# Will this change to a Trainium2 kernel pass its check?

The kernel runs 3 model parts in a row (tinystar, lstm, stablelm) on the 8 cores of one Trainium2 chip. It is written with Tile and Bass and kept as a source tree under src/, which a build step joins into one file. The check builds it, runs it in the instruction-level simulator with the race detector on, and compares the outputs with a reference. The source before the change passes.

## The change

~~~diff
--- a/src/tinystar/load.py
+++ b/src/tinystar/load.py
@@ -27,18 +27,16 @@
     for h, name in enumerate(("b_o", "b_down")):
         load(p.rows[l][0:1, h * D:(h + 1) * D], ins["tinystar_" + name][l:l + 1, :])
     s.done(lane, p.rows[l], p.other16[l])
-def first_columns(s, arena, c, p, l, bank, lane):
+def first_columns(s, arena, c, p, l, bank):
     nc = s.lanes.nc
     n = HEADS + 1
     ps = arena.bank16(bank)[:, 0:n]
-    s.pe.wait(lane, lane.n)
     k = s.pe.mark(nc.tensor.transpose(ps, p.vrows[l][:], c.ident[0:n, 0:n]))
     s.done(s.pe, p.vrows[l])
-    s.dve.wait(lane, lane.n)
     s.dve.mark(nc.vector.tensor_copy(p.vec[l][:, 0:G_M], p.vec16[l][:]))
     s.dve.wait(s.pe, k)
     s.dve.mark(nc.vector.tensor_scalar(p.vec[l][:, B_Q:B_KV], ps[:, 0:HEADS], SCALE, None, Alu.mult))
-    s.dve.mark(nc.vector.tensor_copy(p.vec[l][:, B_KV:B_KV + 1], ps[:, HEADS:n]))
+    s.give(bank, s.dve, s.dve.mark(nc.vector.tensor_copy(p.vec[l][:, B_KV:B_KV + 1], ps[:, HEADS:n])))
     s.done(s.dve, p.vec[l], p.vec16[l])
 def other_columns(s, p, l):
     s.dve.mark(s.lanes.nc.vector.tensor_copy(p.vec[l][:, G_M:B_Q], p.other16[l][:]))
@@ -49,7 +47,7 @@
     down = ins["tinystar_w_down"][l, :, :].rearrange("(b p k) n -> b p k n", p=P, k=KT)
     w_o = ins["tinystar_w_o"][l, :, :].rearrange("(u k e) n -> u e k n", u=2, e=E)
     run = RUN if l else LONG
-    loads = [p.slots.load(view("tinystar_w_q"), run), p.slots.halves(w_o[0], w_o[1], run)]
+    loads = [p.slots.load(view("tinystar_w_q")), p.slots.halves(w_o[0], w_o[1], run)]
     return loads + [p.slots.load(up[:, :, b * D:(b + 1) * D], run) for b in range(BLOCKS)] + [p.slots.load(down[b], run) for b in range(BLOCKS)]
 def loads(ins, p, l):
     return [key_value_weights(ins, p, l), *blocks(ins, p, l)]
--- a/src/tinystar/project.py
+++ b/src/tinystar/project.py
@@ -2,6 +2,7 @@
 from src.common.order import Section
 from src.common.types import P, Act, Alu
 from src.common.warm import warm
+from src.tinystar import load
 from src.tinystar.config import B_A, B_KV, B_Q, E, G_A, KT, PARTS, PER, ROWS, SCALE
 Q_BANKS = (4, 5, 1, 2, 3, 6)
 def round_off(s, p):
@@ -10,14 +11,18 @@
     s.dve.mark(s.lanes.nc.vector.tensor_tensor(low[:], p.x32[:], high[:], Alu.subtract))
     s.done(s.act, high, p.x32)
     s.done(s.dve, *p.x, p.x32)
-def normed(s, arena, c, p, l, gain, bias, x):
+def normed(s, arena, c, p, l, gain, bias, x, columns=None):
     vec = p.vec[l]
     ready = max(norm.centre(s, p.xn[:, part], x[:, part], p) for part in PARTS)
-    tiles = []
-    for h, (lane, ks) in enumerate(((s.dve, range(4)), (s.act, range(4, KT)))):
+    tiles, halves = [], ((s.dve, range(4)), (s.act, range(4, KT)))
+    ends = [norm.turn(s, c, 6 + h, arena.bank16(6 + h), [p.xn[:, k::KT] for k in ks], ready) for h, (_, ks) in enumerate(halves)]
+    if columns:
+        columns()
+        s.dve.wait_self()
+        s.act.wait(s.dve, s.dve.n)
+    for h, (lane, ks) in enumerate(halves):
         ps = arena.bank16(6 + h)
-        n = norm.turn(s, c, 6 + h, ps, [p.xn[:, k::KT] for k in ks], ready)
-        lane.wait(s.pe, n)
+        lane.wait(s.pe, ends[h])
         for i, k in enumerate(ks):
             out = norm.scale(s, lane, p.ht[:, k, :], ps[:, i * P:(i + 1) * P], vec[:, gain + k:gain + k + 1], vec[:, bias + k:bias + k + 1])
             tiles.append((lane, out))
@@ -59,7 +64,8 @@
     norm.power(lanes, c, p)
     with Section(lanes, f"project{l}") as s:
         x = p.x32 if l else p.tokens
-        tiles = normed(s, arena, c, p, l, G_A, B_A, x)
+        columns = None if l else lambda: load.first_columns(s, arena, c, p, 0, 4)
+        tiles = normed(s, arena, c, p, l, G_A, B_A, x, columns)
         s.done(s.dve, p.mv, p.xn, x)
         keys_values(s, arena, p, l, tiles)
         s.done(s.pe, p.xn, c.ident)
--- a/src/tinystar/start.py
+++ b/src/tinystar/start.py
@@ -40,9 +40,7 @@
         s.done(s.pe, p.qt)
         norm.stats(s, [p.tokens[:, part] for part in PARTS], p, EPS)
         s.done(s.dve, p.tokens)
-        load.first_columns(s, arena, c, p, 0, 4, vectors)
-        s.done(s.pe, arena.pairs[2], c.ident)
-        s.done(s.dve, arena.pairs[2])
+        s.done(s.pe, c.ident)
         load.other_vectors(s, ins, p, 0, others)
         load.first_vectors(s, ins, p, 1, others)
         load.other_vectors(s, ins, p, 1, others)
@@ -55,9 +53,7 @@
     with Section(lanes, "vectors") as s:
         load.other_columns(s, p, 0)
         load.other_columns(s, p, 1)
-        load.first_columns(s, arena, c, p, 1, 5, Arrived())
+        load.first_columns(s, arena, c, p, 1, 5)
         s.done(s.pe, arena.pairs[2], c.ident)
         s.done(s.dve, arena.pairs[2])
-class Arrived:
-    n = 0
 
~~~

## Review

The diff moves layer 0's first_columns from start.py into normed of project.py, drops its waits on the vector loads, and adds a give on the bank. The question for this look is how src/tinystar/project.py orders normed, keys_values and the sections around them before the change.

~~~text
$ cat -n src/tinystar/project.py | sed -n '1,80p'
1	from src.common import moves, norm
2	from src.common.order import Section
3	from src.common.types import P, Act, Alu
4	from src.common.warm import warm
5	from src.tinystar.config import B_A, B_KV, B_Q, E, G_A, KT, PARTS, PER, ROWS, SCALE
6	Q_BANKS = (4, 5, 1, 2, 3, 6)
7	def round_off(s, p):
8	    high, low = p.x
9	    s.dve.wait(s.act, moves.copy(s, s.act, high[:], p.x32[:]))
10	    s.dve.mark(s.lanes.nc.vector.tensor_tensor(low[:], p.x32[:], high[:], Alu.subtract))
11	    s.done(s.act, high, p.x32)
12	    s.done(s.dve, *p.x, p.x32)
13	def normed(s, arena, c, p, l, gain, bias, x):
14	    vec = p.vec[l]
15	    ready = max(norm.centre(s, p.xn[:, part], x[:, part], p) for part in PARTS)
16	    tiles = []
17	    for h, (lane, ks) in enumerate(((s.dve, range(4)), (s.act, range(4, KT)))):
18	        ps = arena.bank16(6 + h)
19	        n = norm.turn(s, c, 6 + h, ps, [p.xn[:, k::KT] for k in ks], ready)
20	        lane.wait(s.pe, n)
21	        for i, k in enumerate(ks):
22	            out = norm.scale(s, lane, p.ht[:, k, :], ps[:, i * P:(i + 1) * P], vec[:, gain + k:gain + k + 1], vec[:, bias + k:bias + k + 1])
23	            tiles.append((lane, out))
24	    return tiles
25	def chain(s, out, weights, p, tiles):
26	    for k in range(KT):
27	        s.pe.wait(*tiles[k])
28	        last = s.lanes.nc.tensor.matmul(out, lhsT=weights(k), rhs=p.ht[:, k, :], start=k == 0, stop=k == KT - 1)
29	    return s.pe.mark(last)
30	def keys_values(s, arena, p, l, tiles):
31	    out = arena.bank(0)[:, 0:P]
32	    n = chain(s, out, lambda k: p.wkv[l][:, k, :], p, tiles)
33	    s.dve.wait(s.pe, n)
34	    s.dve.mark(s.lanes.nc.vector.tensor_scalar(p.kv[:], out, p.vec[l][:, B_KV:B_KV + 1], None, Alu.add))
35	    s.hand(s.dve, p.kv)
36	    s.done(s.dve, arena.pairs[0])
37	    s.done(s.pe, p.wkv[l], arena.pairs[0])
38	def queries(s, arena, p, l, w, tiles):
39	    nc = s.lanes.nc
40	    for n, bank in enumerate(Q_BANKS):
41	        out = arena.bank(bank)[:, 0:P]
42	        s.claim(s.pe, bank)
43	        ready = chain(s, out, lambda k: w[:, k, n * P:(n + 1) * P], p, tiles)
44	        for half, lane in enumerate((s.act, s.dve)):
45	            h, rows = 2 * n + half, slice(half * E, (half + 1) * E)
46	            dst = p.qt[0:E, h // PER, :].rearrange("p (m h i) -> p m h i", h=PER, i=ROWS)[:, :, h % PER, :]
47	            src, bias = out[rows].rearrange("p (m i) -> p m i", i=ROWS), p.vec[l][rows, B_Q + h:B_Q + h + 1]
48	            lane.wait(s.pe, ready)
49	            if half:
50	                lane.mark(nc.vector.tensor_scalar(dst, src, SCALE, bias, Alu.mult, Alu.add))
51	            else:
52	                lane.mark(nc.scalar.activation(dst, src, Act.Identity, bias=bias, scale=SCALE))
53	            s.give(bank, lane)
54	            s.done(lane, arena.pairs[bank // 2])
55	    s.done(s.pe, p.ht, *arena.pairs)
56	    s.done(s.dve, p.qt, p.vec[l])
57	    s.done(s.act, p.qt, p.vec[l])
58	def run(lanes, arena, c, p, l):
59	    norm.power(lanes, c, p)
60	    with Section(lanes, f"project{l}") as s:
61	        x = p.x32 if l else p.tokens
62	        tiles = normed(s, arena, c, p, l, G_A, B_A, x)
63	        s.done(s.dve, p.mv, p.xn, x)
64	        keys_values(s, arena, p, l, tiles)
65	        s.done(s.pe, p.xn, c.ident)
66	        w = p.slots.take()
67	        queries(s, arena, p, l, w, tiles)
68	        if l:
69	            round_off(s, p)
70	        s.claim(s.pe, 5)
71	        warm(s, arena, 5, c.ident[:], w[:, 0, 0:512], 10)
72	        p.slots.free(s, w)
73	        c.table(s, Act.Exp)
74	        s.done(s.dve, p.ht, p.rstd)
75	        s.done(s.act, p.ht)
~~~

project.py shows that queries claims each Q bank on PE, bank 4 first and bank 1 later, and that first_columns would now write bank 4 inside the project0 Section. What Section, claim, give, hand, done, wait and wait_self do bears on these hazards. The question is where these names are defined and who else calls them.

~~~text
$ grep -rnE 'class Section|class .*Lane|def (claim|give|hand|done|wait|wait_self|mark|stats|power|centre|turn|scale|load|other_vectors|first_vectors)\b|first_columns|Arrived|wait_self\(' src
src/duet.py:12:    def turn(self, n):
src/tinystar/start.py:20:    s.dve.wait_self()
src/tinystar/start.py:43:        load.first_columns(s, arena, c, p, 0, 4, vectors)
src/tinystar/start.py:58:        load.first_columns(s, arena, c, p, 1, 5, Arrived())
src/tinystar/start.py:61:class Arrived:
src/tinystar/attend.py:16:    def claim(self, *banks):
src/tinystar/attend.py:66:    def turn(self, g, unit):
src/tinystar/attend.py:103:        s.dve.wait_self()
src/tinystar/load.py:11:def first_vectors(s, ins, p, l, lane, engine=None):
src/tinystar/load.py:21:def other_vectors(s, ins, p, l, lane):
src/tinystar/load.py:30:def first_columns(s, arena, c, p, l, bank, lane):
src/common/norm.py:4:def stats(s, chunks, p, eps):
src/common/norm.py:10:    s.dve.wait_self()
src/common/norm.py:12:    s.dve.wait_self()
src/common/norm.py:15:def power(lanes, c, p, send=None):
src/common/norm.py:18:def centre(s, out, x, p):
src/common/norm.py:20:def turn(s, c, bank, ps, tiles, ready):
src/common/norm.py:24:def scale(s, lane, out, ps, gain, bias):
src/common/moves.py:2:def turn(s, c, out, tiles, rows=slice(0, P)):
src/common/stream.py:18:    def load(self, view, run=RUN):
src/common/order.py:1:class Lane:
src/common/order.py:4:    def mark(self, inst, by=1):
src/common/order.py:8:    def wait(self, other, n):
src/common/order.py:12:    def wait_self(self):
src/common/order.py:14:class Lanes:
src/common/order.py:29:class Section:
src/common/order.py:42:    def done(self, lane, *tensors):
src/common/order.py:45:    def hand(self, lane, *tensors, skip=0):
src/common/order.py:52:    def give(self, what, lane, n=None):
src/common/order.py:54:    def claim(self, lane, *what):
src/common/order.py:61:    def load(self, lane, out, in_, *tensors, engine=None, run=None):
src/lstm/cell.py:45:    s.dve.wait_self()
src/lstm/cell.py:53:    s.dve.wait_self()
src/lstm/cell.py:58:    s.dve.wait_self()
src/build.py:158:def load(name):
src/stablelm/attend.py:54:        s.dve.wait_self()
src/stablelm/attend.py:68:        s.dve.wait_self()
src/stablelm/attend.py:70:        s.dve.wait_self()
src/stablelm/attend.py:73:        s.dve.wait_self()
src/stablelm/attend.py:75:        s.dve.wait_self()
(50 lines in all)
~~~

The grep places Lane and Section in src/common/order.py, and lists first_columns at start.py:43 and 58 as callers. The question here is what mark, wait, wait_self, done, hand, give and claim emit, and what a Section does at entry and exit with its lanes' counts.

~~~text
$ cat -n src/common/order.py | sed -n '1,75p'
1	class Lane:
2	    def __init__(self, engine, sem):
3	        self.engine, self.sem, self.n, self.seen = engine, sem, 0, {}
4	    def mark(self, inst, by=1):
5	        inst.then_inc(self.sem, by)
6	        self.n += by
7	        return self.n
8	    def wait(self, other, n):
9	        if n > self.seen.get(other, 0):
10	            self.engine.wait_ge(other.sem, n)
11	            self.seen[other] = n
12	    def wait_self(self):
13	        self.wait(self, self.n)
14	class Lanes:
15	    def __init__(self, tc, dmas):
16	        nc = tc.nc
17	        self.tc, self.nc = tc, nc
18	        self.spare = [tc.alloc_semaphore(f"dma{i}") for i in range(dmas)]
19	        self.pe = Lane(nc.tensor, tc.alloc_semaphore("lane_pe"))
20	        self.act = Lane(nc.scalar, tc.alloc_semaphore("lane_act"))
21	        self.dve = Lane(nc.vector, tc.alloc_semaphore("lane_dve"))
22	        self.pool = Lane(nc.gpsimd, tc.alloc_semaphore("lane_pool"))
23	        self.sp = Lane(nc.sync, None)
24	        self.dmas = []
25	    def dma(self):
26	        lane = Lane(None, self.spare.pop(0))
27	        self.dmas.append(lane)
28	        return lane
29	class Section:
30	    def __init__(self, lanes, name):
31	        self.lanes, self.name, self.keys, self.credits, self.arrivals = lanes, name, {}, {}, {}
32	        self.ends, self.hands, self.banks = {}, [], {}
33	        self.pe, self.act, self.dve, self.pool, self.sp = lanes.pe, lanes.act, lanes.dve, lanes.pool, lanes.sp
34	    def _all(self):
35	        return [self.pe, self.act, self.dve, self.pool, self.sp, *self.lanes.dmas]
36	    def __enter__(self):
37	        for lane in self._all():
38	            lane.n, lane.seen = 0, {}
39	        self.guard = self.lanes.tc.tile_critical(name=self.name, done=self.keys)
40	        self.guard.__enter__()
41	        return self
42	    def done(self, lane, *tensors):
43	        self.banks.update({(lane, t.name): (lane.n, t) for t in tensors if t.name.startswith("banks")})
44	        self.ends.setdefault(lane, {}).update((t.name, t) for t in tensors if not t.name.startswith("banks"))
45	    def hand(self, lane, *tensors, skip=0):
46	        self.hands.append((lane, lane.n + skip, tensors))
47	    def alone(self, c, lane, *tensors):
48	        self.hand(lane, *tensors)
49	        lane.mark(lane.engine.copy(c.spark[:], c.minus_half[:]) if lane is self.act else lane.engine.engine_nop())
50	    def early(self, lane, *tensors):
51	        lane.engine.clobber_nop([lane.engine.lower_ap(t[:]) for t in tensors])
52	    def give(self, what, lane, n=None):
53	        self.credits.setdefault(what, []).append((lane, lane.n if n is None else n))
54	    def claim(self, lane, *what):
55	        for one in what:
56	            for other, n in self.credits.pop(one, ()):
57	                lane.wait(other, n)
58	    def arrived(self, lane, tensor):
59	        for dma, n in self.arrivals.get(tensor.name, ()):
60	            lane.wait(dma, n)
61	    def load(self, lane, out, in_, *tensors, engine=None, run=None):
62	        cap = {"max_dma_last_dim": run} if run else {}
63	        n = lane.mark((engine or self.lanes.nc.sync).dma_start(out=out, in_=in_, **cap), 16)
64	        if tensors:
65	            self.done(lane, *tensors)
66	        return n
67	    def __exit__(self, *args):
68	        if args[0] is None:
69	            for (lane, _), (n, bank) in self.banks.items():
70	                self.keys.setdefault((lane.sem, n), []).append(bank[:])
71	            for lane, n, tensors in self.hands:
72	                self.keys.setdefault((lane.sem, min(n, lane.n)), []).extend(t[:] for t in tensors)
73	            for lane in self._all():
74	                if lane.n:
75	                    self.keys.setdefault((lane.sem, lane.n), []).extend(t[:] for t in self.ends.get(lane, {}).values())
~~~

The grep also places turn, centre and scale in src/common/norm.py, which normed calls, centre before the changed loop, turn and scale in it. The question is which lanes those helpers wait on, which banks they claim or give, and whether calling turn for both halves first alters any count.

~~~text
$ cat -n src/common/norm.py | sed -n '1,50p'
1	from contextlib import nullcontext
2	from src.common import moves
3	from src.common.types import Act, Alu
4	def stats(s, chunks, p, eps):
5	    for i, x in enumerate(chunks):
6	        s.dve.mark(s.lanes.nc.vector.bn_stats(p.st[:, i, :], x))
7	    finish_stats(s, p, eps)
8	def finish_stats(s, p, eps):
9	    nc = s.lanes.nc
10	    s.dve.wait_self()
11	    s.dve.mark(nc.vector.bn_aggr(p.mv[:], p.st[:]))
12	    s.dve.wait_self()
13	    s.dve.mark(nc.vector.tensor_scalar(p.rstd[:], p.mv[:, 1:2], eps, None, Alu.add))
14	    s.hand(s.dve, p.rstd, p.st, p.mv)
15	def power(lanes, c, p, send=None):
16	    with lanes.tc.issue_after(send.ins) if send is not None else nullcontext():
17	        lanes.nc.gpsimd.tensor_tensor(p.rstd[:], p.rstd[:], c.minus_half[:], Alu.pow)
18	def centre(s, out, x, p):
19	    return s.dve.mark(s.lanes.nc.vector.tensor_scalar(out, x, p.mv[:, 0:1], p.rstd[:, 0:1], Alu.subtract, Alu.mult))
20	def turn(s, c, bank, ps, tiles, ready):
21	    s.claim(s.pe, bank)
22	    s.pe.wait(s.dve, ready)
23	    return moves.turn(s, c, ps, tiles)
24	def scale(s, lane, out, ps, gain, bias):
25	    nc = s.lanes.nc
26	    if lane is s.dve:
27	        return lane.mark(nc.vector.tensor_scalar(out, ps, gain, bias, Alu.mult, Alu.add))
28	    return lane.mark(nc.scalar.activation(out, ps, Act.Identity, bias=bias, scale=gain))
~~~

The diff removes the vectors argument and the bank pair releases at start.py:43 to 45. The question is which Section start.py uses around the vector loads, which lanes carry them, and how the section after it, project0 included, follows.

~~~text
$ cat -n src/tinystar/start.py | sed -n '1,63p'
1	from src.common import moves, norm
2	from src.common.order import Section
3	from src.common.types import F32, P, Alu
4	from src.common.warm import warm
5	from src.tinystar import load
6	from src.tinystar.config import E, EPS, NEG, PARTS, ROWS
7	def gaps(nc, gap):
8	    for g in range(P // ROWS):
9	        nc.gpsimd.iota(gap[ROWS * g:ROWS * (g + 1), :], [[-128, 2], [-1, 8], [-8, 16]], base=0, channel_multiplier=8,
10	                       allow_small_or_imprecise_dtypes=True)
11	def rows_beyond(s, p):
12	    nc = s.lanes.nc
13	    s.dve.mark(nc.vector.memset(p.qt[E:P, :, :], 0.0))
14	    s.dve.mark(nc.vector.memset(p.kt[E:P, :, :], 1.0))
15	    s.dve.mark(nc.vector.memset(p.vt[:, :, E:], 1.0))
16	    s.done(s.dve, p.qt, p.kt, p.vt)
17	def masks(s, arena, c, p, gap):
18	    nc = s.lanes.nc
19	    s.dve.mark(nc.vector.tensor_scalar(gap[:], gap[:], c.core[:, 0:1], 0.0, Alu.add, Alu.is_ge))
20	    s.dve.wait_self()
21	    n = s.dve.mark(nc.vector.tensor_scalar(p.mask[:], gap[:], 1.0, -NEG, Alu.subtract, Alu.mult))
22	    s.pe.wait(s.dve, n)
23	    ps = arena.bank16(6)[:, 0:2 * P]
24	    n = moves.turn(s, c, ps, [p.mask[:, j * P:(j + 1) * P] for j in range(2)])
25	    moves.copy_after(s, s.act, p.maskt[:].rearrange("p j n -> p (j n)"), ps, (s.pe, n))
26	    s.done(s.dve, gap, p.mask, c.core)
27	    s.done(s.act, p.maskt, arena.pairs[3])
28	    s.done(s.pe, arena.pairs[3])
29	def run(lanes, arena, c, p, stream, ins, vectors, others):
30	    nc = lanes.nc
31	    gap = arena.region("act", skip=36 * 1024).take("gap", [P, 2 * P], F32)
32	    gaps(nc, gap)
33	    with Section(lanes, "start") as s:
34	        load.first_vectors(s, ins, p, 0, vectors, nc.scalar)
35	        stream.pump(s, 2)
36	        c.load_core(s)
37	        rows_beyond(s, p)
38	        s.pe.wait(s.dve, s.dve.n - 2)
39	        warm(s, arena, 0, c.ident[E:P, :], p.qt[E:P, 0, :], 8)
40	        s.done(s.pe, p.qt)
41	        norm.stats(s, [p.tokens[:, part] for part in PARTS], p, EPS)
42	        s.done(s.dve, p.tokens)
43	        load.first_columns(s, arena, c, p, 0, 4, vectors)
44	        s.done(s.pe, arena.pairs[2], c.ident)
45	        s.done(s.dve, arena.pairs[2])
46	        load.other_vectors(s, ins, p, 0, others)
47	        load.first_vectors(s, ins, p, 1, others)
48	        load.other_vectors(s, ins, p, 1, others)
49	    return gap
50	def later(lanes, arena, c, p, gap):
51	    with Section(lanes, "masks") as s:
52	        masks(s, arena, c, p, gap)
53	        s.done(s.pe, p.mask, c.ident)
54	def second_vectors(lanes, arena, c, p):
55	    with Section(lanes, "vectors") as s:
56	        load.other_columns(s, p, 0)
57	        load.other_columns(s, p, 1)
58	        load.first_columns(s, arena, c, p, 1, 5, Arrived())
59	        s.done(s.pe, arena.pairs[2], c.ident)
60	        s.done(s.dve, arena.pairs[2])
61	class Arrived:
62	    n = 0
~~~

Those lines show that start.py:43 passed the vectors lane, that wait compares a lane count reset at line 38 of order.py, and that turn waits on DVE. The explicit vector DMA waits in first_columns are gone. The question is which tiles first_vectors loads on which lane, and whether each is listed in done.

~~~text
$ cat -n src/tinystar/load.py | sed -n '1,62p'
1	import concourse.bass as bass
2	from src.common.stream import LONG, RUN, Load
3	from src.common.types import P, Alu
4	from src.tinystar.config import B_A, B_KV, B_M, B_Q, B_UP, BLOCKS, D, E, G_A, G_M, HEADS, KT, SCALE
5	def first(s, ins, c, p, lane):
6	    view = ins["tinystar_x"].rearrange("(i c) d -> i c d", c=8)[:, bass.ds(c.pid, 1), :]
7	    return s.load(lane, p.tokens[:], view.rearrange("i c d -> i (c d)"), p.tokens)
8	def key_value_weights(ins, p, l):
9	    view = lambda name: ins[name][l, :, :].rearrange("(p k) n -> p k n", k=KT)
10	    return Load(p.wkv[l], (p.wkv[l][:, :, 0:E], view("tinystar_w_k")), (p.wkv[l][:, :, E:P], view("tinystar_w_v")))
11	def first_vectors(s, ins, p, l, lane, engine=None):
12	    load = lambda out, in_: s.load(lane, out, in_, engine=engine)
13	    for at, name in ((G_A, "g_a"), (B_A, "b_a")):
14	        load(p.vec16[l][:, at:at + KT], ins["tinystar_" + name][l, :].rearrange("(p k) -> p k", k=KT))
15	    heads = ins["tinystar_b_q"][l, :].rearrange("(h e) -> h e", e=E)
16	    for h, name in enumerate(("b_k", "b_v")):
17	        cols = slice(h * E, (h + 1) * E)
18	        load(p.vrows[l][0:HEADS, cols], heads)
19	        load(p.vrows[l][HEADS:HEADS + 1, cols], ins["tinystar_" + name][l:l + 1, :])
20	    s.done(lane, p.vrows[l], p.vec16[l])
21	def other_vectors(s, ins, p, l, lane):
22	    load = lambda out, in_: s.load(lane, out, in_)
23	    for at, name in ((G_M, "g_m"), (B_M, "b_m")):
24	        load(p.other16[l][:, at - G_M:at - G_M + KT], ins["tinystar_" + name][l, :].rearrange("(p k) -> p k", k=KT))
25	    up = ins["tinystar_b_up"][l, :].rearrange("(b p k) -> p b k", p=P, k=KT)
26	    load(p.other16[l][:, B_UP - G_M:].rearrange("p (b k) -> p b k", k=KT), up)
27	    for h, name in enumerate(("b_o", "b_down")):
28	        load(p.rows[l][0:1, h * D:(h + 1) * D], ins["tinystar_" + name][l:l + 1, :])
29	    s.done(lane, p.rows[l], p.other16[l])
30	def first_columns(s, arena, c, p, l, bank, lane):
31	    nc = s.lanes.nc
32	    n = HEADS + 1
33	    ps = arena.bank16(bank)[:, 0:n]
34	    s.pe.wait(lane, lane.n)
35	    k = s.pe.mark(nc.tensor.transpose(ps, p.vrows[l][:], c.ident[0:n, 0:n]))
36	    s.done(s.pe, p.vrows[l])
37	    s.dve.wait(lane, lane.n)
38	    s.dve.mark(nc.vector.tensor_copy(p.vec[l][:, 0:G_M], p.vec16[l][:]))
39	    s.dve.wait(s.pe, k)
40	    s.dve.mark(nc.vector.tensor_scalar(p.vec[l][:, B_Q:B_KV], ps[:, 0:HEADS], SCALE, None, Alu.mult))
41	    s.dve.mark(nc.vector.tensor_copy(p.vec[l][:, B_KV:B_KV + 1], ps[:, HEADS:n]))
42	    s.done(s.dve, p.vec[l], p.vec16[l])
43	def other_columns(s, p, l):
44	    s.dve.mark(s.lanes.nc.vector.tensor_copy(p.vec[l][:, G_M:B_Q], p.other16[l][:]))
45	    s.done(s.dve, p.vec[l], p.other16[l])
46	def blocks(ins, p, l):
47	    view = lambda name: ins[name][l, :, :].rearrange("(p k) n -> p k n", k=KT)
48	    up = view("tinystar_w_up")
49	    down = ins["tinystar_w_down"][l, :, :].rearrange("(b p k) n -> b p k n", p=P, k=KT)
50	    w_o = ins["tinystar_w_o"][l, :, :].rearrange("(u k e) n -> u e k n", u=2, e=E)
51	    run = RUN if l else LONG
52	    loads = [p.slots.load(view("tinystar_w_q"), run), p.slots.halves(w_o[0], w_o[1], run)]
53	    return loads + [p.slots.load(up[:, :, b * D:(b + 1) * D], run) for b in range(BLOCKS)] + [p.slots.load(down[b], run) for b in range(BLOCKS)]
54	def loads(ins, p, l):
55	    return [key_value_weights(ins, p, l), *blocks(ins, p, l)]
~~~

The diff now reads vrows, vec16 and vec of layer 0 in project0, after the start Section at start.py:33 has ended. The question is where these tiles and their regions are allocated, in which order start, second_vectors and project run, and what RUN, LONG and the default run of load in stream.py:18 are.

~~~text
$ grep -rnE 'vrows|vec16|other16|\.vec\b|\bRUN\b|\bLONG\b|project\.run|start\.(run|later|second_vectors)|project\.normed|max_dma_last_dim' src
src/outputs.py:16:        self.nc.sync.dma_start(out=self.outs[0].rearrange("(i c) d -> i c d", c=8), in_=self.y0[:, :, :], max_dma_last_dim=512,
src/tinystar/layers.py:4:    gap = start.run(lanes, arena, c, p, stream, ins, *vectors)
src/tinystar/layers.py:6:        project.run(lanes, arena, c, p, l)
src/tinystar/layers.py:9:            start.later(lanes, arena, c, p, gap)
src/tinystar/layers.py:12:            start.second_vectors(lanes, arena, c, p)
src/tinystar/project.py:14:    vec = p.vec[l]
src/tinystar/project.py:34:    s.dve.mark(s.lanes.nc.vector.tensor_scalar(p.kv[:], out, p.vec[l][:, B_KV:B_KV + 1], None, Alu.add))
src/tinystar/project.py:47:            src, bias = out[rows].rearrange("p (m i) -> p m i", i=ROWS), p.vec[l][rows, B_Q + h:B_Q + h + 1]
src/tinystar/project.py:56:    s.done(s.dve, p.qt, p.vec[l])
src/tinystar/project.py:57:    s.done(s.act, p.qt, p.vec[l])
src/tinystar/plan.py:42:        self.vrows = [const.take(f"ts_vrows{l}", [VECTORS - B_Q, P], BF16) for l in range(LAYERS)]
src/tinystar/plan.py:43:        self.vec16 = [const.take(f"ts_vec16{l}", [P, G_M], BF16) for l in range(LAYERS)]
src/tinystar/plan.py:44:        self.other16 = [const.take(f"ts_other16{l}", [P, B_Q - G_M], BF16) for l in range(LAYERS)]
src/tinystar/plan.py:45:        self.vec = [const.take(f"ts_vec{l}", [P, VECTORS], F32) for l in range(LAYERS)]
src/tinystar/ffn.py:65:                                                              bias=p.vec[l][:, B_UP + t:B_UP + t + 1]))
src/tinystar/ffn.py:90:        s.done(s.dve, p.mv, p.rstd, p.xn, p.vec[l], p.x32, pairs[3])
src/tinystar/ffn.py:91:        s.done(s.act, p.vec[l], pairs[3])
src/tinystar/ffn.py:105:        s.done(s.act, p.vec[l], pairs[0], pairs[2], pairs[3])
src/tinystar/load.py:2:from src.common.stream import LONG, RUN, Load
src/tinystar/load.py:14:        load(p.vec16[l][:, at:at + KT], ins["tinystar_" + name][l, :].rearrange("(p k) -> p k", k=KT))
src/tinystar/load.py:18:        load(p.vrows[l][0:HEADS, cols], heads)
src/tinystar/load.py:19:        load(p.vrows[l][HEADS:HEADS + 1, cols], ins["tinystar_" + name][l:l + 1, :])
src/tinystar/load.py:20:    s.done(lane, p.vrows[l], p.vec16[l])
src/tinystar/load.py:24:        load(p.other16[l][:, at - G_M:at - G_M + KT], ins["tinystar_" + name][l, :].rearrange("(p k) -> p k", k=KT))
src/tinystar/load.py:26:    load(p.other16[l][:, B_UP - G_M:].rearrange("p (b k) -> p b k", k=KT), up)
src/tinystar/load.py:29:    s.done(lane, p.rows[l], p.other16[l])
src/tinystar/load.py:35:    k = s.pe.mark(nc.tensor.transpose(ps, p.vrows[l][:], c.ident[0:n, 0:n]))
src/tinystar/load.py:36:    s.done(s.pe, p.vrows[l])
src/tinystar/load.py:38:    s.dve.mark(nc.vector.tensor_copy(p.vec[l][:, 0:G_M], p.vec16[l][:]))
src/tinystar/load.py:40:    s.dve.mark(nc.vector.tensor_scalar(p.vec[l][:, B_Q:B_KV], ps[:, 0:HEADS], SCALE, None, Alu.mult))
src/tinystar/load.py:41:    s.dve.mark(nc.vector.tensor_copy(p.vec[l][:, B_KV:B_KV + 1], ps[:, HEADS:n]))
src/tinystar/load.py:42:    s.done(s.dve, p.vec[l], p.vec16[l])
src/tinystar/load.py:44:    s.dve.mark(s.lanes.nc.vector.tensor_copy(p.vec[l][:, G_M:B_Q], p.other16[l][:]))
src/tinystar/load.py:45:    s.done(s.dve, p.vec[l], p.other16[l])
src/tinystar/load.py:51:    run = RUN if l else LONG
src/common/stream.py:2:RUN, LONG = 512, 1536
src/common/stream.py:18:    def load(self, view, run=RUN):
src/common/stream.py:21:        return Load(t, *split(t[:], view, 1 if run == RUN else 2), run=run)
src/common/stream.py:22:    def halves(self, low, high, run=RUN):
src/common/stream.py:23:        load, n = self.load(low), 1 if run == RUN else 2
(50 lines in all)
~~~

The guard at order.py:39 is tile_critical with a done table, so the arrival of the vector rows now rests on Tile ordering between start and project0. The question is where lib/concourse defines tile_critical and how it handles the done table and entry waits.

~~~text
$ grep -rnE 'tile_critical|critical.*done|done.*critical|_critical\b' lib/concourse
(library or docs, not printed)
~~~

The grep pointed to the definition of tile_critical in tile_rust.pyi at line 849, with an aside in line 673. load.py:20 lists vrows and vec16 as done on the vectors lane. The question is whether the done table makes a later section wait for that DMA semaphore on the right engines, and what it refuses.

~~~text
$ cat -n lib/concourse/tile_rust.pyi | sed -n '849,928p'
(library or docs, not printed)
~~~

The earlier grep shows stream.py:18 with run defaulting to RUN, and lines 21 and 23 choose 1 or 2 as the last argument of split on it; the diff moves layer 0 w_q to that default. The question is whether counts, lanes and queue order stay consistent for the shorter run.

~~~text
$ cat -n src/common/stream.py | sed -n '1,80p'
1	RING = 10
2	RUN, LONG = 512, 1536
3	def split(out, in_, n):
4	    return [(out[:, i:i + n], in_[:, i:i + n]) for i in range(0, out.shape[1], n)]
5	class Load:
6	    def __init__(self, tensor, *copies, run=None):
7	        self.tensor, self.copies, self.names, self.run = tensor, copies, [tensor.name], run
8	    def over(self, *tensors):
9	        self.names += [t.name for t in tensors]
10	        return self
11	class Slots:
12	    def __init__(self, tensors):
13	        self.tensors, self.put, self.got = tensors, 0, 0
14	    def free(self, s, *tensors):
15	        s.hand(s.pe, *tensors)
16	        for t in tensors:
17	            s.give(t.name, s.pe)
18	    def load(self, view, run=RUN):
19	        self.put += 1
20	        t = self.tensors[(self.put - 1) % len(self.tensors)]
21	        return Load(t, *split(t[:], view, 1 if run == RUN else 2), run=run)
22	    def halves(self, low, high, run=RUN):
23	        load, n = self.load(low), 1 if run == RUN else 2
24	        half = load.tensor.shape[0] // 2
25	        return Load(load.tensor, *split(load.tensor[0:half], low, n), *split(load.tensor[half:], high, n), run=run)
26	    def take(self):
27	        self.got += 1
28	        return self.tensors[(self.got - 1) % len(self.tensors)]
29	class Stream:
30	    def __init__(self, lanes):
31	        self.lanes = lanes
32	        self.rings = [lanes.dma() for i in range(RING)]
33	        self.loads, self.sent = [], 0
34	    def add(self, loads):
35	        self.loads += loads
36	    def pump(self, s, n=1):
37	        for load in self.loads[self.sent:self.sent + n]:
38	            lane = self.rings[self.sent % RING]
39	            s.sp.wait(lane, lane.n)
40	            s.claim(s.sp, *load.names)
41	            for out, in_ in load.copies:
42	                s.load(lane, out, in_, run=load.run)
43	            s.hand(lane, load.tensor)
44	            s.arrivals.setdefault(load.tensor.name, []).append((lane, lane.n))
45	            self.sent += 1
~~~

The grep shows layers.py:4, 6, 9 and 12 calling start.run, project.run, later and second_vectors. The question is which sections lie between start and project0, where the masks section and other users of bank 4 stand, and whether second_vectors, which writes vec of layer 0, follows project0.

~~~text
$ cat -n src/tinystar/layers.py | sed -n '1,40p'
1	from src.tinystar import attend, ffn, project, start
2	from src.tinystar.config import LAYERS
3	def run(lanes, arena, c, p, stream, exchange, ins, vectors, y, tail, keys):
4	    gap = start.run(lanes, arena, c, p, stream, ins, *vectors)
5	    for l in range(LAYERS):
6	        project.run(lanes, arena, c, p, l)
7	        exchange.gather(p.kvall[l][:], p.kv[:])
8	        if l == 0:
9	            start.later(lanes, arena, c, p, gap)
10	        attend.run(lanes, arena, c, p, l, stream, (14, 16)[l])
11	        if l == 0:
12	            start.second_vectors(lanes, arena, c, p)
13	        beside = (lambda s: attend.clear(s, p)) if l == 0 else lambda s: keys.turn(s, 14)
14	        if l == 0:
15	            ffn.run(lanes, arena, c, p, l, stream, exchange, (1, 1, 0), beside)
16	        else:
17	            ffn.run(lanes, arena, c, p, l, stream, exchange, (2, 3, 0), beside, y, tail)
~~~

tile_rust.pyi only gave the signature of tile_critical, so its entry waits stay unread; layers.py puts project0 right after start and second_vectors later. With transpose gone, start's PE lane holds warm alone, and order.py:74 keys the ends of a lane only with a nonzero count. Does warm mark PE, does moves.turn, and what follows in Section exit?

~~~text
$ grep -rnE 'def (warm|turn|bank16|bank|region|take)\b|tensor\.(matmul|transpose)|pe\.mark|\.done\(s\.pe|guard|clear|class (Arena|Region)|pairs|last' src/common
src/common/norm.py:20:def turn(s, c, bank, ps, tiles, ready):
src/common/warm.py:1:def warm(s, arena, bank, lhs, rhs, n):
src/common/warm.py:4:        last = s.lanes.nc.tensor.matmul(arena.bank(bank), lhsT=lhs, rhs=rhs, start=True, stop=True)
src/common/warm.py:6:        s.pe.mark(last)
src/common/warm.py:7:        s.done(s.pe, arena.pairs[bank // 2])
src/common/moves.py:2:def turn(s, c, out, tiles, rows=slice(0, P)):
src/common/moves.py:6:        last = s.lanes.nc.tensor.transpose(out[0:cols, at:at + n], t, c.ident[rows, rows])
src/common/moves.py:8:    return s.pe.mark(last)
src/common/arena.py:12:class Region:
src/common/arena.py:15:    def take(self, name, shape, dtype):
src/common/arena.py:23:class Arena:
src/common/arena.py:28:        self.pairs = [nc.alloc_psum_tensor(f"banks{2 * i}{2 * i + 1}", [P, 1024], F32) for i in range(4)]
src/common/arena.py:31:    def region(self, name, skip=0):
src/common/arena.py:34:    def bank(self, i, n=1):
src/common/arena.py:36:        return self.pairs[i // 2][:, first:first + 512 * n]
src/common/arena.py:37:    def bank16(self, i, n=1):
src/common/stream.py:26:    def take(self):
src/common/order.py:39:        self.guard = self.lanes.tc.tile_critical(name=self.name, done=self.keys)
src/common/order.py:40:        self.guard.__enter__()
src/common/order.py:62:        cap = {"max_dma_last_dim": run} if run else {}
src/common/order.py:76:        return self.guard.__exit__(*args)
~~~

The grep answers: warm.py:6-7 marks PE and lists its banks, and moves.py:8 marks the last transpose; order.py:76 only closes the guard, so how Tile turns the done table into waits is unread and stays open. Bank 4, counts and engine order close on printed lines. Does the check on the changed kernel agree with passes?

## Verdict

1. The change moves layer 0's first_columns from start into normed of project0, issues both turns first, drops the explicit vector DMA waits and loads w_q of layer 0 with RUN.
2. DMA arrival: load.py:34 and 37 ordered the transpose and the copy. Now load.py:20 and order.py:75 list vrows and vec16 under the vectors semaphore at its final count, so Tile should make project0 wait. The body of tile_critical was not read; this is the weightiest risk, open but likely covered.
3. vec: DVE writes it, then wait_self orders the DVE readers (norm.py:27, project.py:34 and 50), and the ACT wait on DVE orders norm.py:28 and project.py:52.
4. Bank 4: DVE waits for the transpose count k. The new give records the last DVE read, and project.py:42 claims bank 4 on PE before its matmul. Lines 54 and 55 list the pairs at later counts.
5. Engine order: PE runs turn 6, turn 7, then the transpose; the turns wait on DVE for centre's count. DVE waits on k, which needs no later DVE instruction, so no cycle appears. Line 19 had no claim credit between the turns.
6. PE in start: warm.py:6 marks, so c.ident and qt keep a key.
7. w_q: stream.py:21 cuts pieces of 1, not 2; order.py:63 counts each and stream.py:43 hands the total.
8. The calls keep their order at layers.py:4, 6 and 12.

Forecast: passes.

## The check

~~~text
tile_stack_tinystar_lstm_stablelm.py: 35 modules, 1712 lines
Relative error of output 0 in the simulator: 4.566e-03
Relative error of output 1 in the simulator: 4.888e-03
Relative error of output 2 in the simulator: 5.971e-03
1 passed
~~~

## What the pass rests on

The check answers yes: the changed kernel passed, so the DMA arrivals that stayed unread did not fail it. The vec tile of layer 0 is now written by DVE and read by ACT in the same Section, and the ACT wait on DVE in normed joins them. Without that wait, does the run report a race on ts_vec0?

The ACT wait on DVE after columns() in normed orders the ACT scales of p.ht (norm.py:28) after the DVE copy that writes columns 0:G_M of ts_vec0. Without it, ACT still waits for ends[1], the count of turn 7 on PE, and turn 7 waits on DVE for centre, issued on DVE before the copy. Nothing then orders the copy with the ACT reads of gain and bias. The copy likely ends before turn 7, so the bytes are likely there, and the race detector should name ts_vec0.

~~~diff
--- a/src/tinystar/project.py
+++ b/src/tinystar/project.py
@@ -19,7 +19,6 @@
     if columns:
         columns()
         s.dve.wait_self()
-        s.act.wait(s.dve, s.dve.n)
     for h, (lane, ks) in enumerate(halves):
         ps = arena.bank16(6 + h)
         lane.wait(s.pe, ends[h])
~~~

Data race: the build succeeds, and the simulator stops with RaceCondition between the DVE write of ts_vec0 and an ACT activation that reads gain or bias from it in project0.

~~~text
tile_stack_tinystar_lstm_stablelm.py: 35 modules, 1711 lines
E   concourse.bass_interp.WorkerRaceCondition: Worker process crashed during simulation: 1 (exit code 1), 2 (exit code 1), 3 (exit code 1), 4 (exit code 1), 5 (exit code 1), 6 (exit code 1), 7 (exit code 1), 8 (exit code 1)
E   Worker 1 raised bass_rust.RaceCondition: Single-core race (core 0)
E   READ(timed_kernel/ts_vec0_135) without proper synchronization with prior op WRITE(timed_kernel/ts_vec0_135) which is DVE instruction #17, but this READ is only synchronized with DVE instructions through #16.
E   Prior Instruction I-382 : DVE TensorCopy wait:S[dma12]>=96 out=[dt.float32@timed_kernel/ts_vec0_135_set:[[49, 128], [1, 12]]] in=[dt.bfloat16@timed_kernel/ts_vec160_131_set:[[12, 128], [1, 12]]]  update:S[lane_dve]++1 layer=timed_kernel
E   Current Instruction I-392 : ACT Activation wait:S[DMAHOSTGEN0_88]>=16 out=[dt.bfloat16@timed_kernel/ts_ht_101_set+512:[[768, 128], [1, 128]]] in=[dt.bfloat16@banks67_set+1024:[[2048, 128], [1, 128]], dt.float32@timed_kernel/ts_vec0_135_set+10:[[49, 128], [1, 1]], dt.float32@timed_kernel/ts_vec0_135_set+4:[[49, 128], [1, 1]], 0] func=ActivationFunctionType.Identity  update:S[lane_act]++1 layer=timed_kernel
E   Prior WRITE AP: PhysicalAccessPattern(ap=[[49, 128], [1, 12]], offset=0, dtype=dt.float32, dynamic_ap_info=None, memref='timed_kernel/ts_vec0_135', memsetref='timed_kernel/ts_vec0_135_set', shape_register=None, bass_ap=None)
E   Current READ AP: PhysicalAccessPattern(ap=[[49, 128], [1, 1]], offset=10, dtype=dt.float32, dynamic_ap_info=None, memref='timed_kernel/ts_vec0_135', memsetref='timed_kernel/ts_vec0_135_set', shape_register=None, bass_ap=None)
E   Shadow view of prior WRITE:63
E   Shadow view of current READ:86
E   Prior Instruction Traceback:
E     File "test_sim_stack_tinystar_lstm_stablelm.py", line 1161, in test_tile_stack_tinystar_lstm_stablelm
E       _rtest()
E     File "test_sim_stack_tinystar_lstm_stablelm.py", line 867, in test_tile_stack_tinystar_lstm_stablelm
E       _ret = tile_stack_tinystar_lstm_stablelm_kernel(tc, ins, outs)
E     File "src/main.py:10, in tile_stack_tinystar_lstm_stablelm_kernel
E       schedule__run(tc, ins, outs)
E     File "src/schedule.py:51, in schedule__run
E       tinystar_layers__run(lanes, arena, c, ts, stream, exchange, ins, vectors, ls.y0, hand_over, keys)
E     File "src/tinystar/layers.py:6, in tinystar_layers__run
E       tinystar_project__run(lanes, arena, c, p, l)
E     File "src/tinystar/project.py:67, in tinystar_project__run
E       tiles = tinystar_project__normed(s, arena, c, p, l, tinystar_config__G_A, tinystar_config__B_A, x, columns)
E     File "src/tinystar/project.py:20, in tinystar_project__normed
E       columns()
E     File "src/tinystar/project.py:66, in <lambda>
E       columns = None if l else lambda: tinystar_load__first_columns(s, arena, c, p, 0, 4)
E     File "src/tinystar/load.py:36, in tinystar_load__first_columns
E       s.dve.mark(nc.vector.tensor_copy(p.vec[l][:, 0:tinystar_config__G_M], p.vec16[l][:]))
E   Current Instruction Traceback:
E     File "test_sim_stack_tinystar_lstm_stablelm.py", line 1161, in test_tile_stack_tinystar_lstm_stablelm
E       _rtest()
E     File "test_sim_stack_tinystar_lstm_stablelm.py", line 867, in test_tile_stack_tinystar_lstm_stablelm
E       _ret = tile_stack_tinystar_lstm_stablelm_kernel(tc, ins, outs)
E     File "src/main.py:10, in tile_stack_tinystar_lstm_stablelm_kernel
E       schedule__run(tc, ins, outs)
E     File "src/schedule.py:51, in schedule__run
E       tinystar_layers__run(lanes, arena, c, ts, stream, exchange, ins, vectors, ls.y0, hand_over, keys)
E     File "src/tinystar/layers.py:6, in tinystar_layers__run
E       tinystar_project__run(lanes, arena, c, p, l)
E     File "src/tinystar/project.py:67, in tinystar_project__run
...
E     File "src/common/norm.py:28, in common_norm__scale
E       return lane.mark(nc.scalar.activation(out, ps, common_types__Act.Identity, bias=bias, scale=gain))
E   caused by RuntimeError: in instruction I-392: OpDebugInfo(OpDebugInfoData { op_name: None, tensorizer_id: None, filename: Some("tile_stack_tinystar_lstm_stablelm.py"), lineno: Some(308), bass_funcname: Some("common_norm__scale"), kernel_name: Some("test_tile_stack_tinystar_lstm_stablelm:timed_kernel"), 
E   (The other workers' errors are in this exception's `raised`, and on stderr.)
1 failed
~~~

## Why

In the changed kernel, first_columns writes ts_vec0 on DVE inside project0, and ACT reads gain and bias from it at norm.py:28. The ACT wait on lane_dve after columns() in normed orders the two. With just that wait removed, the run stopped with RaceCondition: the DVE copy was instruction #17, and the ACT read was synchronized with DVE through #16. The arrival of ts_vec160 shows as a wait for dma12 at 96 on that copy, matching six loads of 16 in load.py:14-19; no run isolates it, nor the bank 4 give or the w_q split. In these runs, the ACT reads of ts_vec0 held with the DVE write in an earlier Section or with an ACT wait for a DVE count taken after it, and raced when the write shared their Section without that wait.

Read before the verdict: src/tinystar/project.py:1-80, src/common/order.py:1-75, src/common/norm.py:1-50, src/tinystar/start.py:1-63, src/tinystar/load.py:1-62, lib/concourse/tile_rust.pyi:849-928, src/common/stream.py:1-80, src/tinystar/layers.py:1-40.
